# Will this change to a Trainium2 kernel pass its check?

The kernel runs 3 model parts in a row (gptneo, yuan, nllbd) on the 8 cores of one Trainium2 chip. It is written with Tile and Bass and kept as a source tree under src/, which a build step joins into one file. The check builds it, runs it in the instruction-level simulator with the race detector on, and compares the outputs with a reference. The source before the change passes.

## The change

~~~diff
--- a/src/nllbd/load.py
+++ b/src/nllbd/load.py
@@ -14,7 +14,7 @@
     out = [(k.at["mem"][:, :, :], k.ins["nllbd_mem"][:, :].rearrange("(p a) c -> p a c", a=3), None)]
     return out + [(k.at[n][:, :, :], tiles(k, n), None) for n in ("w_ck", "w_cv")]
 def loads(k):
-    out = [(k.at["w_att"][:, i, :, :], tiles(k, n), ("sc_pe", 2)) for i, n in enumerate(("w_q", "w_k", "w_v", "w_cq"))]
+    out = [(k.at["w_att"][:, i, :, :], tiles(k, n), ("got_mix", 16)) for i, n in enumerate(("w_q", "w_k", "w_v", "w_cq"))]
     for u, n, gate in ((0, "w_o", "got_y1"), (1, "w_co", "got_mix3")):
         src = k.ins[f"nllbd_{n}"][:, :].rearrange("(t p) n -> p t n", p=128)
         out += [(k.at["w_out"][:, u, t : t + 2, :], src[:, t : t + 2, :], (gate, 16)) for t in (0, 2, 4, 6)]
--- a/src/schedule.py
+++ b/src/schedule.py
@@ -20,7 +20,9 @@
     stream.batch(k, "small", load.small(k), k.act)
     stream.feed(k, 0, load.up(k) + load.down(k) + nllbd_load.memory(k))
     stream.feed(k, yuan.W_LOADS, yuan_load.projections(k), ahead=2)
-    stream.feed(k, yuan.KEY_LOADS, yuan_load.keys(k) + yuan_load.values(k))
+    keys_values = yuan_load.keys(k) + yuan_load.values(k)
+    stream.feed(k, yuan.KEY_LOADS, keys_values[:4], ahead=2)
+    stream.feed(k, yuan.KEY_LOADS + 4, keys_values[4:])
     stream.feed(k, nllbd.ATT_LOADS, nllbd_load.loads(k))
     consts.make(k)
     norm.emit(k)
@@ -65,7 +67,6 @@
     )
     merge.emit(k, 0, at["mixes3"], "got_mix3", [x])
     nllbd_norm.emit(k, 1, banks, [("merge_pe", 1), ("merge_pe", 2)])
-    merge.split(k)
     nllbd_project.cross(k)
     k.pe.wait_ge(sem["proj_act"], 3)
     vc = [at["vc"][:, j * 128 : j * 128 + 128] for j in range(3)]
@@ -73,6 +74,7 @@
         k, 1, at["qct"][:, :], at["kct"][:, :], vc, nllbd_vectors.own(k, "b_cv"), at["mixtc"][:, :], at["mixesc"][:, :, :],
         "got_mixc",
     )
+    merge.split(k)
     k.pe.wait_ge(sem["split"], 2)
     merge.emit(k, 1, at["mixesc"], "got_mixc", [at["x2hi"], at["x2lo"]])
     nllbd_norm.emit(k, 2, banks, [("merge_pe", 3), ("merge_pe", 4)])
--- a/src/yuan/load.py
+++ b/src/yuan/load.py
@@ -8,7 +8,7 @@
     return out
 def keys(k):
     past = blocks(k.ins["yuan_k_past"])
-    return [(k.at["kv"][:, n : n + 2, :], past[:, n : n + 2, :], None if n else ("got_y0t", 16)) for n in range(0, 32, 2)]
+    return [(k.at["kv"][:, n : n + 2, :], past[:, n : n + 2, :], ("got_y0t", 16) if n == 8 else None) for n in range(0, 32, 2)]
 def values(k):
     past = blocks(k.ins["yuan_v_past"])
     return [(k.at["kv"][:, n : n + 2, :], past[:, n : n + 2, :], ("kt_pe", n + 2)) for n in range(0, 32, 2)]
~~~

## Review

The change moves gates in src/nllbd/load.py and src/yuan/load.py; in src/schedule.py it splits the feed of keys and values, with ahead=2 for the first four loads, and moves merge.split later. Which files make up src/, so that the stream queue, the memory placement and the semaphores can be found?

~~~text
$ wc -l src/*
    1 src/NAME
  206 src/build.py
   73 src/common/arena.py
   11 src/common/bias.py
   30 src/common/consts.py
    6 src/common/exchange.py
   13 src/common/kit.py
   17 src/common/names.py
   19 src/common/norms.py
   11 src/common/pe.py
    3 src/common/softmax.py
   11 src/common/stream.py
    5 src/common/vectors.py
   14 src/gptneo/config.py
   27 src/gptneo/down.py
   33 src/gptneo/finish.py
   25 src/gptneo/load.py
   35 src/gptneo/norm.py
   33 src/gptneo/up.py
   13 src/main.py
   44 src/nllbd/attend.py
   18 src/nllbd/config.py
   21 src/nllbd/finish.py
   23 src/nllbd/load.py
   32 src/nllbd/memory.py
   29 src/nllbd/merge.py
   42 src/nllbd/mlp.py
   25 src/nllbd/norm.py
   33 src/nllbd/project.py
   25 src/nllbd/vectors.py
   95 src/schedule.py
   19 src/yuan/config.py
   21 src/yuan/keys.py
   20 src/yuan/load.py
   20 src/yuan/output.py
   30 src/yuan/project.py
   42 src/yuan/rotate.py
   17 src/yuan/scores.py
   38 src/yuan/soft.py
   25 src/yuan/values.py
   15 src/yuan/vectors.py
 1220 total
~~~

The listing shows 41 files, among them src/common/stream.py, src/common/arena.py and src/schedule.py. In what order does src/schedule.py issue the feeds, the phases and the waits, and what does it do around merge.split?

~~~text
$ cat -n src/schedule.py | sed -n '1,80p'
1	from src.common import bias, consts, exchange, pe, stream
2	from src.gptneo import down, finish, load, norm, up
3	from src.nllbd import attend, memory, merge, mlp, project as nllbd_project
4	from src.nllbd import config as nllbd
5	from src.nllbd import finish as nllbd_finish
6	from src.nllbd import load as nllbd_load
7	from src.nllbd import norm as nllbd_norm
8	from src.nllbd import vectors as nllbd_vectors
9	from src.yuan import keys, output, project, rotate, scores, soft, values, vectors
10	from src.yuan import config as yuan
11	from src.yuan import load as yuan_load
12	def store(k):
13	    flat = [k.at[f"y{i}_all"][:, :, :].rearrange("p a c -> p (a c)") for i in range(3)]
14	    for f in range(4):
15	        k.act.dma_start(k.outs[0][f::4, :], flat[0][32 * f : 32 * f + 32, :])
16	    k.sp.dma_start(k.outs[2][:, :], flat[2])
17	    k.sp.dma_start(k.outs[1][:, :], flat[1])
18	def gptneo_layer(k):
19	    stream.batch(k, "rows", load.rows(k), k.act)
20	    stream.batch(k, "small", load.small(k), k.act)
21	    stream.feed(k, 0, load.up(k) + load.down(k) + nllbd_load.memory(k))
22	    stream.feed(k, yuan.W_LOADS, yuan_load.projections(k), ahead=2)
23	    stream.feed(k, yuan.KEY_LOADS, yuan_load.keys(k) + yuan_load.values(k))
24	    stream.feed(k, nllbd.ATT_LOADS, nllbd_load.loads(k))
25	    consts.make(k)
26	    norm.emit(k)
27	    stream.batch(k, "cos", yuan_load.small(k), k.pool)
28	    stream.batch(k, "small3", nllbd_load.small(k), k.pool)
29	    consts.later(k)
30	    up.emit(k)
31	    down.emit(k)
32	    vectors.emit(k)
33	    nllbd_vectors.emit(k)
34	    finish.emit(k)
35	    memory.emit(k)
36	def yuan_layer(k):
37	    project.emit(k)
38	    rotate.emit(k)
39	    bias.make(k)
40	    consts.causal(k, nllbd.NEG)
41	    stream.batch(k, "w_o", yuan_load.w_o(k), k.pool)
42	    exchange.gather(k, k.at["y0_all"][:, :, :], k.at["y0"][:, :], "got_y0")
43	    for n in range(34):
44	        if n < 32:
45	            keys.emit(k, n)
46	        if n >= 2:
47	            scores.emit(k, n - 2)
48	    soft.emit(k)
49	    values.emit(k)
50	    output.emit(k)
51	def nllbd_layer(k):
52	    at, sem = k.at, k.sem
53	    x = at["y1_all"][:, 0:4, :].rearrange("p a c -> p (a c)")
54	    banks = [k.bank[4][:, :], k.bank[5][:, :]]
55	    pe.warm(k, 0, 10, at["w_o"][:, 0:2, :].rearrange("p t n -> p (t n)"))
56	    k.pe.wait_ge(sem["got_y1"], exchange.ALL)
57	    k.pe.wait_ge(sem["causal"], 2)
58	    nllbd_norm.emit(k, 0, [x[:, 0:512], x[:, 512:1024]], [("got_y1", exchange.ALL)] * 2)
59	    nllbd_project.own(k)
60	    k.pe.wait_ge(sem["proj_act"], 2)
61	    k.pe.wait_ge(sem["proj_dve"], 1)
62	    attend.emit(
63	        k, 0, at["qkt"][:, 0:128], at["qkt"][:, 128:256], [at["v3"]], nllbd_vectors.own(k, "b_v"),
64	        at["mixt3"][:, :], at["mixes3"][:, :, :], "got_mix3",
65	    )
66	    merge.emit(k, 0, at["mixes3"], "got_mix3", [x])
67	    nllbd_norm.emit(k, 1, banks, [("merge_pe", 1), ("merge_pe", 2)])
68	    merge.split(k)
69	    nllbd_project.cross(k)
70	    k.pe.wait_ge(sem["proj_act"], 3)
71	    vc = [at["vc"][:, j * 128 : j * 128 + 128] for j in range(3)]
72	    attend.emit(
73	        k, 1, at["qct"][:, :], at["kct"][:, :], vc, nllbd_vectors.own(k, "b_cv"), at["mixtc"][:, :], at["mixesc"][:, :, :],
74	        "got_mixc",
75	    )
76	    k.pe.wait_ge(sem["split"], 2)
77	    merge.emit(k, 1, at["mixesc"], "got_mixc", [at["x2hi"], at["x2lo"]])
78	    nllbd_norm.emit(k, 2, banks, [("merge_pe", 3), ("merge_pe", 4)])
79	    merge.keep(k)
80	    nllbd_finish.own_columns(k)
~~~

Lines 21 to 24 issue the feeds, ahead of the phases; lines 66 to 79 put merge.split before nllbd_project.cross and wait on sem split before the second merge. How do stream.feed and stream.batch in src/common/stream.py pick the queue, the semaphore and the ahead wait for each load?

~~~text
$ cat -n src/common/stream.py | sed -n '1,11p'
1	from src.common.names import LOAD, RING
2	def feed(k, first, loads, ahead=4):
3	    for i, (dst, src, gate) in enumerate(loads, first):
4	        if gate:
5	            k.sp.wait_ge(k.sem[gate[0]], gate[1])
6	        if i >= ahead:
7	            k.sp.wait_ge(k.sem[f"ring{(i - ahead) % RING}"], LOAD * ((i - ahead) // RING + 1))
8	        k.sp.dma_start(dst, src).then_inc(k.sem[f"ring{i % RING}"], LOAD)
9	def batch(k, sem, loads, engine):
10	    for dst, src in loads:
11	        engine.dma_start(dst, src).then_inc(k.sem[sem], 16)
~~~

In src/common/stream.py the sp queue waits the gate, then the ring semaphore of the load that lies ahead places back, then issues. The destinations of the loads are tiles kv, w_att and w_out among others. Where does src/common/arena.py place these tiles, and which other tiles lie on the same bytes?

~~~text
$ cat -n src/common/arena.py | sed -n '1,73p'
1	from math import prod
2	from src.common.names import BF16, F32
3	BASE, END = 16512, 229344
4	A = BASE
5	B = A + 65536
6	D = B + 65536
7	E = D + 24576
8	LANES = (
9	    (A, 65536, (("w_up", [128, 16, 1024], BF16), ("w_down", [128, 8, 2048], BF16))),
10	    (B + 40960, 24576, (
11	        ("x", [128, 2048], BF16), ("h", [128, 2048], BF16), ("ht", [128, 16, 128], BF16),
12	        ("hidt", [128, 8, 128], BF16), ("part", [128, 8, 256], BF16), ("parts", [128, 8, 256], BF16),
13	        ("b_up", [1, 1024], BF16),
14	    )),
15	    (B + 40960, 512, (("y0sq", [128, 256], BF16),)),
16	    (A, 65536, (("kv", [128, 32, 1024], BF16),)),
17	    (B, 65536, (("kt", [128, 32, 1024], BF16),)),
18	    (B, 2048, (("gb3", [6, 1024], BF16),)),
19	    (D, 24576, (("w_qkv", [128, 3, 8, 512], BF16),)),
20	    (B + 2048, 38912, (
21	        ("mem", [128, 3, 1024], BF16), ("memt", [128, 8, 384], BF16), ("w_ck", [128, 8, 128], BF16), ("w_cv", [128, 8, 128], BF16),
22	        ("gb_rows", [32, 128], BF16), ("x_own", [128, 256], BF16),
23	    )),
24	    (D, 24576, (("pick", [8, 8, 128], BF16), ("causal", [128, 128], BF16))),
25	    (B, 65536, (
26	        ("w_att", [128, 4, 8, 128], BF16), ("w_out", [128, 2, 8, 1024], BF16), ("w_up3", [128, 8, 512], BF16),
27	        ("w_down3", [128, 4, 1024], BF16),
28	    )),
29	    (A, 65536, (
30	        ("h3", [128, 1024], BF16), ("ht3", [128, 8, 128], BF16), ("stats3", [128, 2, 6], F32), ("mv3", [128, 2], F32),
31	        ("rstd3", [128, 1], F32), ("qkt", [128, 256], BF16), ("qct", [128, 128], BF16), ("v3", [128, 128], BF16),
32	        ("p3", [128, 2, 384], BF16), ("inv3", [128, 2, 128], BF16), ("pt3", [128, 2, 384], BF16), ("shift3", [128, 2], F32),
33	        ("tot3", [128, 2], F32), ("mixt3", [128, 128], BF16), ("mixtc", [128, 128], BF16), ("x2hi", [128, 1024], BF16), ("x2lo", [128, 1024], BF16),
34	        ("x3", [128, 1024], F32), ("hidt3", [128, 512], BF16), ("part3", [128, 8, 128], BF16), ("x3_own", [128, 128], F32),
35	        ("y2", [128, 128], BF16),
36	    )),
37	    (E, 8192, (*((f"turn{i}", [128, 256], F32) for i in (1, 2, 3, 4)),)),
38	    (E, 8192, (
39	        ("p0", [128, 128], F32), ("p1", [128, 128], F32), ("pn", [128, 256], BF16), ("pt", [128, 256], BF16),
40	        ("pd", [128, 8, 256], BF16),
41	    )),
42	    (E, 8192, (("y1_all", [128, 8, 256], BF16),)),
43	    (E + 8192, 16384, (("spread", [128, 8, 1024], BF16),)),
44	    (E + 8192, 16384, (
45	        ("mixes3", [128, 8, 128], BF16), ("mixesc", [128, 8, 128], BF16), ("parts3", [128, 8, 128], BF16),
46	        ("y2_all", [128, 8, 128], BF16),
47	    )),
48	    (E + 24576, END - E - 24576, (
49	        ("ident", [128, 128], BF16), ("perm", [128, 128], BF16), ("unperm", [128, 128], BF16), ("ones", [1, 128], BF16), ("mhalf", [128, 1], F32),
50	        ("gb", [128, 32], F32), ("b_down", [1, 256], BF16),
51	        ("g_next", [1, 256], BF16), ("turns", [1, 192], BF16), ("g_next32", [128, 2], F32), ("stats", [128, 4, 6], F32), ("mv", [128, 2], F32),
52	        ("rstd", [128, 1], F32), ("y0", [128, 256], BF16),
53	        ("msg0", [128, 129], F32), ("msgs0", [128, 8, 129], F32), ("y0_all", [128, 8, 256], BF16),
54	        ("w_o", [128, 16, 256], BF16), ("cos", [128, 128], F32), ("sin", [128, 64], F32),
55	        ("ms", [128, 1], F32), ("rs", [128, 1], F32), ("q16", [128, 256], BF16), ("v16", [128, 256], BF16),
56	        ("s_new", [128, 2], F32), ("p_new", [128, 2], F32), ("shift", [128, 2], F32), ("sum", [128, 2], F32), ("tot", [128, 2], F32),
57	        ("own8", [128, 8], F32), ("rsq", [128, 1], F32), ("diag0", [128, 128], BF16), ("diag1", [128, 128], BF16),
58	        ("mixt", [128, 256], BF16), ("mixes", [128, 8, 256], BF16), ("y1", [128, 256], BF16),
59	        ("gb3f", [128, 6, 8], F32), ("own3t", [128, 7], F32), ("up3t", [128, 4], F32),
60	        ("kct", [128, 384], BF16), ("vc", [128, 384], BF16), ("own3", [7, 128], BF16), ("wide3", [2, 1024], BF16), ("up3", [4, 128], BF16),
61	    )),
62	)
63	def spots():
64	    out = {}
65	    for base, room, tensors in LANES:
66	        at = base
67	        for name, shape, dtype in tensors:
68	            out[name] = (at, shape, dtype)
69	            at += -(-prod(shape[1:]) * (4 if dtype == F32 else 2) // 32) * 32
70	        assert at <= base + room, (tensors[0][0], at - base, room)
71	    return out
72	def place(nc, name, offset, shape, dtype):
73	    return nc.alloc_sbuf_tensor_at(name, shape, dtype, offset=offset)
~~~

kv lies at A over w_up and w_down, and the first four key loads lose the got_y0t gate. Hazards: kv over w_up, split's banks and engine order. Are the up and down loads gated in src/gptneo/load.py?

~~~text
$ cat -n src/gptneo/load.py | sed -n '1,25p'
1	from concourse import bass
2	from src.gptneo import config
3	SMALL = 4
4	def up(k):
5	    w = k.ins["gptneo_w_up"][:, :].rearrange("(t p) n -> p t n", p=128)
6	    out = [(k.at["x"][:, :], k.ins["gptneo_x"][:, :], None)]
7	    return out + [(k.at["w_up"][:, t : t + 2, :], w[:, t : t + 2, :], None) for t in range(0, 16, 2)]
8	def down(k):
9	    w = k.ins["gptneo_w_down"][:, :].rearrange("(t p) n -> p t n", p=128)
10	    return [(k.at["w_down"][:, j, :], w[:, j, :], None) for j in range(8)]
11	def rows(k):
12	    g, b = k.ins["gptneo_g_m"][:], k.ins["gptneo_b_m"][:]
13	    return [
14	        (k.at["gb_rows"][0:16, :], g.rearrange("(t p) -> t p", p=128)),
15	        (k.at["gb_rows"][16:32, :], b.rearrange("(t p) -> t p", p=128)),
16	    ]
17	def small(k):
18	    pid = k.act.partition_id()
19	    x = k.ins["gptneo_x"][:, bass.ds(pid * config.COLS, config.COLS)]
20	    return [
21	        (k.at["b_up"][:, :], k.ins["gptneo_b_up"][:].unsqueeze(0)),
22	        (k.at["b_down"][:, :], k.ins["gptneo_b_down"][:].unsqueeze(0)),
23	        (k.at["g_next"][:, :], k.ins["yuan_g_a"][:].unsqueeze(0)),
24	        (k.at["x_own"][:, :], x),
25	    ]
~~~

The load list of src/gptneo/load.py is printed above. In what order, and behind which ring waits, do the PE instructions in src/gptneo/up.py read w_up, and which semaphore do they raise?

~~~text
$ cat -n src/gptneo/up.py | sed -n '1,33p'
1	from src.common.names import ACT, LOAD, RING
2	from src.gptneo import config
3	from src.gptneo.load import SMALL
4	def emit(k):
5	    at, sem = k.at, k.sem
6	    for t in range(16):
7	        i = config.UP_LOADS + t // 2
8	        k.pe.wait_ge(sem[f"ring{i % RING}"], LOAD * (i // RING + 1))
9	        if t // 4 % 2 == 0:
10	            k.pe.wait_ge(sem["n1_act"], t // 8 * 4 + t % 4 + 1)
11	        else:
12	            k.pe.wait_ge(sem["n1_dve"], 12 + t // 8 * 4 + t % 4 + 1)
13	        for j in range(8):
14	            k.pe.matmul(
15	                k.bank[4 + j // 4][:, j % 4 * 128 : j % 4 * 128 + 128],
16	                at["w_up"][:, t, j * 128 : j * 128 + 128], at["ht"][:, t, :],
17	                start=t == 0 and j % 4 == 0, stop=False, skip_group_check=True,
18	            )
19	    k.pe.wait_ge(sem["small"], 16 * SMALL)
20	    for j in range(8):
21	        mm = k.pe.matmul(
22	            k.bank[4 + j // 4][:, j % 4 * 128 : j % 4 * 128 + 128],
23	            at["b_up"][:, j * 128 : j * 128 + 128], at["ones"][:, :],
24	            start=False, stop=j % 4 == 3, skip_group_check=True,
25	        )
26	        if j % 4 == 3:
27	            mm.then_inc(sem["up_pe"], 1)
28	    for half in range(2):
29	        k.act.wait_ge(sem["up_pe"], half + 1)
30	        k.act.activation(
31	            at["hidt"][:, 4 * half : 4 * half + 4, :], k.bank[4 + half][:, :].rearrange("p (j n) -> p j n", j=4),
32	            ACT.Gelu_apprx_tanh,
33	        ).then_inc(sem["up_act"], 1)
~~~

The readers of w_up decide whether the ungated key loads can overwrite it early. The loads pass the gate got_y0t before the change. Where in src/ are got_y0t, got_mix, sc_pe, split, ring, W_LOADS, KEY_LOADS and ATT_LOADS set or waited for?

~~~text
$ grep -rnE 'got_y0t|got_mix\b|"got_mix"|sc_pe|split|ring|W_LOADS|KEY_LOADS|ATT_LOADS|_LOADS' src
src/gptneo/down.py:7:        i = config.DOWN_LOADS + j
src/gptneo/down.py:8:        k.pe.wait_ge(sem[f"ring{i % RING}"], LOAD * (i // RING + 1))
src/gptneo/norm.py:6:    k.dve.wait_ge(sem["ring0"], LOAD)
src/gptneo/config.py:5:X_LOADS = 0
src/gptneo/config.py:6:UP_LOADS = 1
src/gptneo/config.py:7:DOWN_LOADS = 9
src/gptneo/config.py:8:END_LOADS = 17
src/gptneo/up.py:7:        i = config.UP_LOADS + t // 2
src/gptneo/up.py:8:        k.pe.wait_ge(sem[f"ring{i % RING}"], LOAD * (i // RING + 1))
src/gptneo/finish.py:33:    exchange.gather(k, at["msgs0"][:, :, :], at["msg0"][:, :], "got_y0t")
src/nllbd/config.py:1:from src.gptneo.config import END_LOADS as MEM_LOADS
src/nllbd/config.py:2:from src.yuan.config import LAST_LOADS
src/nllbd/config.py:6:ATT_LOADS = LAST_LOADS
src/nllbd/config.py:7:O_LOADS = LAST_LOADS + 4, LAST_LOADS + 8
src/nllbd/config.py:8:UP_LOADS = LAST_LOADS + 12
src/nllbd/config.py:9:DOWN_LOADS = LAST_LOADS + 14
src/nllbd/mlp.py:6:    for i in range(config.UP_LOADS, config.UP_LOADS + 4):
src/nllbd/mlp.py:7:        k.pe.wait_ge(sem[f"ring{i % RING}"], LOAD * (i // RING + 1))
src/nllbd/project.py:5:    for i in range(config.ATT_LOADS, config.ATT_LOADS + 4):
src/nllbd/project.py:6:        k.pe.wait_ge(sem[f"ring{i % RING}"], LOAD * (i // RING + 1))
src/nllbd/merge.py:14:            i = config.O_LOADS[u] + t // 2
src/nllbd/merge.py:16:                k.pe.wait_ge(sem[f"ring{i % RING}"], LOAD * (i // RING + 1))
src/nllbd/merge.py:19:def split(k):
src/nllbd/merge.py:23:        k.act.activation(at["x2hi"][:, cols], k.bank[4 + n][:, :], ACT.Copy).then_inc(sem["split_act"], 1)
src/nllbd/merge.py:24:        k.dve.wait_ge(sem["split_act"], n + 1)
src/nllbd/merge.py:25:        k.dve.tensor_tensor(at["x2lo"][:, cols], k.bank[4 + n][:, :], at["x2hi"][:, cols], OP.subtract).then_inc(sem["split"], 1)
src/nllbd/memory.py:6:    for i in range(config.MEM_LOADS, config.MEM_LOADS + 3):
src/nllbd/memory.py:7:        k.pe.wait_ge(sem[f"ring{i % RING}"], LOAD * (i // RING + 1))
src/nllbd/load.py:17:    out = [(k.at["w_att"][:, i, :, :], tiles(k, n), ("sc_pe", 2)) for i, n in enumerate(("w_q", "w_k", "w_v", "w_cq"))]
src/schedule.py:22:    stream.feed(k, yuan.W_LOADS, yuan_load.projections(k), ahead=2)
src/schedule.py:23:    stream.feed(k, yuan.KEY_LOADS, yuan_load.keys(k) + yuan_load.values(k))
src/schedule.py:24:    stream.feed(k, nllbd.ATT_LOADS, nllbd_load.loads(k))
src/schedule.py:68:    merge.split(k)
src/schedule.py:76:    k.pe.wait_ge(sem["split"], 2)
src/common/stream.py:7:            k.sp.wait_ge(k.sem[f"ring{(i - ahead) % RING}"], LOAD * ((i - ahead) // RING + 1))
src/common/stream.py:8:        k.sp.dma_start(dst, src).then_inc(k.sem[f"ring{i % RING}"], LOAD)
src/common/names.py:6:    *(f"ring{i}" for i in range(RING)),
src/common/names.py:10:    "got_parts", "got_y0t", "got_y0",
src/common/names.py:12:    "sc_pe", "soft_dve", "soft_act", "pv_pe", "mix_act", "w_o", "o_pe", "o_act",
src/common/names.py:13:    "got_mix", "got_y1",
(72 lines in all)
~~~

In src/gptneo/load.py and src/common/stream.py no gate ties sp to the PE reads of w_up in src/gptneo/up.py lines 13 to 18; only got_y0t did, raised in src/gptneo/finish.py line 33. The list was cut off at 40 lines. Where do got_y0t, got_mix, sc_pe and the _LOADS stand in src/yuan?

~~~text
$ grep -rnE 'got_y0t|got_mix|sc_pe|_LOADS|ring' src/yuan
src/yuan/soft.py:11:        k.dve.wait_ge(sem["sc_pe"], h + 1)
src/yuan/config.py:1:from src.gptneo.config import END_LOADS
src/yuan/config.py:5:FIRST = END_LOADS + 3
src/yuan/config.py:6:W_LOADS = FIRST
src/yuan/config.py:7:KEY_LOADS = FIRST + 6
src/yuan/config.py:8:VALUE_LOADS = FIRST + 22
src/yuan/config.py:9:LAST_LOADS = FIRST + 38
src/yuan/output.py:6:    exchange.gather(k, at["mixes"][:, :, :], at["mixt"][:, :], "got_mix")
src/yuan/output.py:11:    k.pe.wait_ge(sem["got_mix"], exchange.ALL)
src/yuan/values.py:8:        i = config.VALUE_LOADS + g // 2
src/yuan/values.py:9:        k.pe.wait_ge(sem[f"ring{i % RING}"], LOAD * (i // RING + 1))
src/yuan/project.py:7:    k.dve.wait_ge(sem["got_y0t"], exchange.ALL)
src/yuan/project.py:17:    k.pe.wait_ge(sem["got_y0t"], exchange.ALL)
src/yuan/project.py:21:            i = config.W_LOADS + 2 * c + t // 8
src/yuan/project.py:23:                k.pe.wait_ge(sem[f"ring{i % RING}"], LOAD * (i // RING + 1))
src/yuan/scores.py:17:            mm.then_inc(sem["sc_pe"], 1)
src/yuan/load.py:11:    return [(k.at["kv"][:, n : n + 2, :], past[:, n : n + 2, :], None if n else ("got_y0t", 16)) for n in range(0, 32, 2)]
src/yuan/keys.py:5:    at, sem, i, bank = k.at, k.sem, config.KEY_LOADS + n // 2, 4 + n % 4
src/yuan/keys.py:6:    k.pe.wait_ge(sem[f"ring{i % RING}"], LOAD * (i // RING + 1))
~~~

The second hazard is split behind attend. How does src/nllbd/merge.py use banks 4 and 5 in emit and split, and on which semaphores do split and keep depend?

~~~text
$ cat -n src/nllbd/merge.py | sed -n '1,29p'
1	from src.common import bias, exchange, pe
2	from src.common.names import ACT, LOAD, OP, RING
3	from src.nllbd import config
4	HALVES = slice(0, 512), slice(512, 1024)
5	def emit(k, u, mixes, arrived, x):
6	    at, sem = k.at, k.sem
7	    for n, cols in enumerate(HALVES):
8	        pairs = [bias.along_columns(k, at["wide3"], u, cols)] + [(at["ident"][:, :], part[:, cols]) for part in x]
9	        pe.chain(k, k.bank[4 + n][:, :], pairs, stop=False)
10	    pe.warm(k, 0, 8 - 2 * u, at["w_o"][:, 0:2, :].rearrange("p t n -> p (t n)"))
11	    k.pe.wait_ge(sem[arrived], exchange.ALL)
12	    for n, cols in enumerate(HALVES):
13	        for t in range(8):
14	            i = config.O_LOADS[u] + t // 2
15	            if n == 0 and t % 2 == 0:
16	                k.pe.wait_ge(sem[f"ring{i % RING}"], LOAD * (i // RING + 1))
17	            mm = pe.chain(k, k.bank[4 + n][:, :], [(mixes[:, t, :], at["w_out"][:, u, t, cols])], start=False, stop=t == 7)
18	        mm.then_inc(sem["merge_pe"], 1)
19	def split(k):
20	    at, sem = k.at, k.sem
21	    for n, cols in enumerate(HALVES):
22	        k.act.wait_ge(sem["merge_pe"], n + 1)
23	        k.act.activation(at["x2hi"][:, cols], k.bank[4 + n][:, :], ACT.Copy).then_inc(sem["split_act"], 1)
24	        k.dve.wait_ge(sem["split_act"], n + 1)
25	        k.dve.tensor_tensor(at["x2lo"][:, cols], k.bank[4 + n][:, :], at["x2hi"][:, cols], OP.subtract).then_inc(sem["split"], 1)
26	def keep(k):
27	    for n, cols in enumerate(HALVES):
28	        k.act.wait_ge(k.sem["merge_pe"], n + 3)
29	        k.act.activation(k.at["x3"][:, cols], k.bank[4 + n][:, :], ACT.Copy).then_inc(k.sem["keep"], 1)
~~~

The split reads banks 4 and 5 on act and dve. Which banks and tiles does src/nllbd/attend.py write in the second call, which split now follows, and which waits does it hold?

~~~text
$ cat -n src/nllbd/attend.py | sed -n '1,44p'
1	from src.common import exchange, pe, softmax
2	from src.common.names import ACT, OP
3	def emit(k, u, qt, kt, values, bias, mixt, mixes, arrived):
4	    at, sem, keys = k.at, k.sem, kt.shape[1]
5	    d, a, p0, d0, a0 = sem["at_dve"], sem["at_act"], 6 * u, 8 * u, 3 * u
6	    banks = (3, 0) if u == 0 else (3, 2)
7	    for h in range(2):
8	        rows, out = slice(64 * h, 64 * h + 64), k.bank[banks[h]][:, 0:keys]
9	        mm = pe.chain(k, out, [(qt[rows, :], kt[rows, :])], stop=u == 1, tile_position=(64 * h, 0))
10	        if u == 0:
11	            mm = pe.chain(k, out, [(at["ident"][:, :], at["causal"][:, :])], start=False)
12	        mm.then_inc(sem["at_pe"], 1)
13	    for h in range(2):
14	        shift, tot, scores = at["shift3"][:, h : h + 1], at["tot3"][:, h : h + 1], k.bank[banks[h]][:, 0:keys]
15	        k.dve.wait_ge(sem["at_pe"], p0 + h + 1)
16	        k.dve.reduce_max(shift, scores, axis=k.x_axis, negate=True).then_inc(d, 1)
17	        k.act.wait_ge(d, d0 + h + 1)
18	        softmax.exp(k, at["p3"][:, h, 0:keys], scores, shift, 1.0, tot, a)
19	    for h in range(2):
20	        tot = at["tot3"][:, h : h + 1]
21	        k.dve.wait_ge(a, a0 + h + 1)
22	        k.dve.reciprocal(tot, tot).then_inc(d, 1)
23	        k.dve.wait_ge(d, d0 + 2 * h + 3)
24	        k.dve.tensor_scalar(at["inv3"][:, h, :], at["ident"][:, :], tot, None, op0=OP.mult).then_inc(d, 1)
25	        k.pe.wait_ge(d, d0 + 2 * h + 4)
26	        for j in range(keys // 128):
27	            tile = k.bank[6 + h][:, j * 128 : j * 128 + 128]
28	            mm = k.pe.matmul(tile, at["p3"][:, h, j * 128 : j * 128 + 128], at["inv3"][:, h, :])
29	        mm.then_inc(sem["at_pe"], 1)
30	    k.act.wait_ge(sem["at_pe"], p0 + 3)
31	    k.act.activation(at["pt3"][:, 0, 0:keys], k.bank[6][:, 0:keys], ACT.Copy).then_inc(a, 1)
32	    k.dve.wait_ge(sem["at_pe"], p0 + 4)
33	    k.dve.tensor_copy(at["pt3"][:, 1, 0:keys], k.bank[7][:, 0:keys]).then_inc(d, 1)
34	    for h in range(2):
35	        if h == 0:
36	            k.pe.wait_ge(a, a0 + 3)
37	        else:
38	            k.pe.wait_ge(d, d0 + 7)
39	        pairs = [(v[:, 64 * h : 64 * h + 64], at["pt3"][:, h, j * 128 : j * 128 + 128]) for j, v in enumerate(values)]
40	        pe.chain(k, k.bank[1][64 * h : 64 * h + 64, 0:128], pairs, tile_position=(0, 64 * h)).then_inc(sem["at_pe"], 1)
41	    k.dve.wait_ge(sem["at_pe"], p0 + 6)
42	    k.dve.tensor_scalar(mixt, k.bank[1][:, 0:128], bias, None, op0=OP.add).then_inc(d, 1)
43	    k.pool.wait_ge(d, d0 + 8)
44	    exchange.gather(k, mixes, mixt, arrived)
~~~

The attend function runs between cross and the new place of split. Which banks does nllbd_project.cross write, and do own and cross wait for the loads at ATT_LOADS?

~~~text
$ cat -n src/nllbd/project.py | sed -n '1,33p'
1	from src.common.names import ACT, LOAD, OP, RING
2	from src.nllbd import config, norm, vectors
3	def own(k):
4	    at, sem = k.at, k.sem
5	    for i in range(config.ATT_LOADS, config.ATT_LOADS + 4):
6	        k.pe.wait_ge(sem[f"ring{i % RING}"], LOAD * (i // RING + 1))
7	    for n, t in enumerate(norm.ORDER):
8	        norm.wait_tile(k, 0, t)
9	        w, h = at["w_att"], at["ht3"][:, t, :]
10	        for c, (lhst, rhs) in enumerate(((w[:, 0, t, :], h), (w[:, 1, t, :], h), (h, w[:, 2, t, :]))):
11	            mm = k.pe.matmul(k.bank[c][:, 0:128], lhst, rhs, start=n == 0, stop=n == 7)
12	            if n == 7:
13	                mm.then_inc(sem["proj_pe"], 1)
14	    k.act.wait_ge(sem["proj_pe"], 1)
15	    k.act.activation(
16	        at["qkt"][:, 0:128], k.bank[0][:, 0:128], ACT.Identity, bias=vectors.own(k, "b_q"), scale=config.SCALE
17	    ).then_inc(sem["proj_act"], 1)
18	    k.dve.wait_ge(sem["proj_pe"], 2)
19	    k.dve.tensor_scalar(
20	        at["qkt"][:, 128:256], k.bank[1][:, 0:128], vectors.own(k, "b_k"), None, op0=OP.add
21	    ).then_inc(sem["proj_dve"], 1)
22	    k.act.wait_ge(sem["proj_pe"], 3)
23	    k.act.activation(at["v3"][:, :], k.bank[2][:, 0:128], ACT.Copy).then_inc(sem["proj_act"], 1)
24	def cross(k):
25	    at, sem = k.at, k.sem
26	    for n, t in enumerate(norm.ORDER):
27	        norm.wait_tile(k, 1, t)
28	        mm = k.pe.matmul(k.bank[0][:, 0:128], at["w_att"][:, 3, t, :], at["ht3"][:, t, :], start=n == 0, stop=n == 7)
29	    mm.then_inc(sem["proj_pe"], 1)
30	    k.act.wait_ge(sem["proj_pe"], 4)
31	    k.act.activation(
32	        at["qct"][:, :], k.bank[0][:, 0:128], ACT.Identity, bias=vectors.own(k, "b_cq"), scale=config.SCALE
33	    ).then_inc(sem["proj_act"], 1)
~~~

Attend and cross name banks 0 to 3, 6 and 7, not split's 4 and 5. Nothing read yet ties the first key loads to the PE reads of w_up. Which lines name sp as the engine, so that every wait standing on the sp queue ahead of the key loads is known?

~~~text
$ grep -rnE '\bsp\b|\.barrier|drain' src
src/schedule.py:16:    k.sp.dma_start(k.outs[2][:, :], flat[2])
src/schedule.py:17:    k.sp.dma_start(k.outs[1][:, :], flat[1])
src/schedule.py:90:        k.sp.wait_ge(k.sem["got_y0"], exchange.ALL)
src/schedule.py:91:        k.sp.wait_ge(k.sem["got_y1"], exchange.ALL)
src/schedule.py:92:        k.sp.wait_ge(k.sem["got_y2"], exchange.ALL)
src/schedule.py:94:            k.sp.clobber_nop([k.sp.lower_ap(k.at[name][:, :, :])])
src/common/kit.py:7:        self.pool, self.sp = tc.nc.gpsimd, tc.nc.sync
src/common/stream.py:5:            k.sp.wait_ge(k.sem[gate[0]], gate[1])
src/common/stream.py:7:            k.sp.wait_ge(k.sem[f"ring{(i - ahead) % RING}"], LOAD * ((i - ahead) // RING + 1))
src/common/stream.py:8:        k.sp.dma_start(dst, src).then_inc(k.sem[f"ring{i % RING}"], LOAD)
~~~

The grep over src/ shows the complete sp list: no line there waits on up_pe or on a reader of w_up. The w_up hazard stays unclosed by any line. Does the check report it as a data race?

## Verdict

1. The change lets key loads n = 0, 2, 4, 6 issue without got_y0t, which now guards n = 8; it moves w_att to got_mix and split behind attend.
2. Memory: arena.py lines 9 and 16 put w_up and kv both at A, each index 1024 BF16 = 2048 bytes. kv blocks 0 to 7 thus cover w_up tiles 0 to 7, which PE reads in up.py lines 14 to 18.
3. Before, got_y0t (finish.py line 33) came near the end of the first layer. Now stream.py lines 4 to 8 leave only ring waits, with ahead = 2: loads 26 to 29 (17 + 3 + 6) wait for loads 24 to 27. The ring shows DMA completion, not PE reads. Feed lines 21 and 22 carry no gates, and the other waits in the sp grep, src/schedule.py lines 90 to 92 on got_y0, got_y1 and got_y2, stand after the feeds. This hazard fires: a write not ordered with the PE reads, a data race.
4. Split reads banks 4 and 5; attend and cross name 0 to 3, 6 and 7; PE still waits for split 2 before the second merge. Closed.
5. PE likely reads w_up earlier in simulated time than key loads land, so an unordered write weighs more than a bad read. The detector's rule of order was not read.

Forecast: data race.

## The check

~~~text
tile_stack_gptneo_yuan_nllbd.py: 39 modules, 1056 lines
E   concourse.bass_interp.WorkerRaceCondition: Worker process crashed during simulation: 1 (exit code 1), 2 (exit code 1), 3 (exit code 1), 4 (exit code 1), 5 (exit code 1), 6 (exit code 1), 7 (exit code 1), 8 (exit code 1)
E   Worker 1 raised bass_rust.RaceCondition: Single-core race (core 0)
E   WRITE(timed_kernel/kv_104) without proper synchronization with prior op READ(timed_kernel/w_up_94) which is PE instruction #18, but this WRITE is only synchronized with PE instructions through #0. The current op is SDMA packets on HWDGE queue of SP (qSPDynamicHW) engines 0,1,2,3,4,5,6,7,8,9,10,11,12,13,14,15 (#26 on engine 0).
E   Prior Instruction I-481 :  PE Matmult wait:S[n1_act]>=1 out=[dt.float32@bank4_set:[[512, 128], [1, 128]]] in=[dt.bfloat16@timed_kernel/ht_98_set:[[2048, 128], [1, 128]], dt.bfloat16@timed_kernel/w_up_94_set:[[16384, 128], [1, 128]]] start_tensor_calc=True stop_tensor_calc=False tile_size=(128, 128) tile_position=(0, 0)  layer=timed_kernel
E   Current Instruction I-260 :  SP DMACopy wait:S[ring0]>=64 out=[dt.bfloat16@timed_kernel/kv_104_set:[[32768, 128], [1024, 2], [1, 1024]]] in=[dt.bfloat16@yuan_k_past_set:[[1024, 128], [131072, 2], [1, 1024]]] queue=qSPDynamicHW mode=Copy oob_is_err=True cce_op=AluOpType.bypass single_packet=False ant_dge_precooked=True  update:S[ring2]+=16 layer=timed_kernel
E   Prior READ AP: PhysicalAccessPattern(ap=[[16384, 128], [1, 128]], offset=0, dtype=dt.bfloat16, dynamic_ap_info=None, memref='timed_kernel/w_up_94', memsetref='timed_kernel/w_up_94_set', shape_register=None, bass_ap=None)
E   Current WRITE AP: PhysicalAccessPattern(ap=[[32768, 128], [1024, 2], [1, 1024]], offset=0, dtype=dt.bfloat16, dynamic_ap_info=None, memref='timed_kernel/kv_104', memsetref='timed_kernel/kv_104_set', shape_register=None, bass_ap=None)
E   Shadow view of prior READ:98
E   Shadow view of current WRITE:9
E   Prior Instruction Traceback:
E     File "test_sim_stack_gptneo_yuan_nllbd.py", line 1161, in test_tile_stack_gptneo_yuan_nllbd
E       _rtest()
E     File "test_sim_stack_gptneo_yuan_nllbd.py", line 867, in test_tile_stack_gptneo_yuan_nllbd
E       _ret = tile_stack_gptneo_yuan_nllbd_kernel(tc, ins, outs)
E     File "src/main.py:13, in tile_stack_gptneo_yuan_nllbd_kernel
E       schedule__run(k)
E     File "src/schedule.py:88, in schedule__run
E       schedule__gptneo_layer(k)
E     File "src/schedule.py:32, in schedule__gptneo_layer
E       gptneo_up__emit(k)
E     File "src/gptneo/up.py:14, in gptneo_up__emit
E       k.pe.matmul(
E   Current Instruction Traceback:
E     File "test_sim_stack_gptneo_yuan_nllbd.py", line 1161, in test_tile_stack_gptneo_yuan_nllbd
E       _rtest()
E     File "test_sim_stack_gptneo_yuan_nllbd.py", line 867, in test_tile_stack_gptneo_yuan_nllbd
E       _ret = tile_stack_gptneo_yuan_nllbd_kernel(tc, ins, outs)
E     File "src/main.py:13, in tile_stack_gptneo_yuan_nllbd_kernel
E       schedule__run(k)
E     File "src/schedule.py:88, in schedule__run
E       schedule__gptneo_layer(k)
E     File "src/schedule.py:24, in schedule__gptneo_layer
E       common_stream__feed(k, yuan_config__KEY_LOADS, keys_values[:4], ahead=2)
E     File "src/common/stream.py:8, in common_stream__feed
E       k.sp.dma_start(dst, src).then_inc(k.sem[f"ring{i % common_names__RING}"], common_names__LOAD)
E   caused by RuntimeError: in instruction I-260: OpDebugInfo(OpDebugInfoData { op_name: None, tensorizer_id: None, filename: Some("tile_stack_gptneo_yuan_nllbd.py"), lineno: Some(179), bass_funcname: Some("common_stream__feed"), kernel_name: Some("test_tile_stack_gptneo_yuan_nllbd:timed_kernel"), 
E   (The other workers' errors are in this exception's `raised`, and on stderr.)
1 failed
~~~

## Finding the cause

The check answered yes: RaceCondition, the kv write of SP against the w_up read of PE at src/gptneo/up.py line 14. A gate must follow those reads. Who raises and who waits on up_pe in src/, and with which counts?

~~~text
$ grep -rnE 'up_pe|"got_y0t"|"got_mix"' src
src/gptneo/up.py:27:            mm.then_inc(sem["up_pe"], 1)
src/gptneo/up.py:29:        k.act.wait_ge(sem["up_pe"], half + 1)
src/gptneo/finish.py:33:    exchange.gather(k, at["msgs0"][:, :, :], at["msg0"][:, :], "got_y0t")
src/nllbd/load.py:17:    out = [(k.at["w_att"][:, i, :, :], tiles(k, n), ("got_mix", 16)) for i, n in enumerate(("w_q", "w_k", "w_v", "w_cq"))]
src/common/names.py:8:    "n1_dve", "n1_pe", "n1_act", "up_pe", "up_act", "down_pe", "down_act", "down_dve",
src/common/names.py:10:    "got_parts", "got_y0t", "got_y0",
src/common/names.py:13:    "got_mix", "got_y1",
src/yuan/output.py:6:    exchange.gather(k, at["mixes"][:, :, :], at["mixt"][:, :], "got_mix")
src/yuan/output.py:11:    k.pe.wait_ge(sem["got_mix"], exchange.ALL)
src/yuan/project.py:7:    k.dve.wait_ge(sem["got_y0t"], exchange.ALL)
src/yuan/project.py:17:    k.pe.wait_ge(sem["got_y0t"], exchange.ALL)
src/yuan/load.py:11:    return [(k.at["kv"][:, n : n + 2, :], past[:, n : n + 2, :], ("got_y0t", 16) if n == 8 else None) for n in range(0, 32, 2)]
~~~

The grep over src/ gives the users of up_pe. The source wait of the got_mix broadcast was left unread before: on which semaphore does pool wait in src/yuan/output.py before the gather?

~~~text
$ cat -n src/yuan/output.py | sed -n '1,20p'
1	from src.common import exchange
2	from src.common.names import ACT
3	def emit(k):
4	    at, sem = k.at, k.sem
5	    k.pool.wait_ge(sem["mix_act"], 1)
6	    exchange.gather(k, at["mixes"][:, :, :], at["mixt"][:, :], "got_mix")
7	    k.pe.wait_ge(sem["w_o"], 16 * 4)
8	    k.pe.wait_ge(sem["qkv_act"], 1)
9	    acc = k.bank[3][:, 0:256]
10	    k.pe.matmul(acc, at["unperm"][:, :], at["y0"][:, :], start=True, stop=False)
11	    k.pe.wait_ge(sem["got_mix"], exchange.ALL)
12	    for t in range(16):
13	        mm = k.pe.matmul(
14	            acc, at["mixes"][:, t // 2, t % 2 * 128 : t % 2 * 128 + 128], at["w_o"][:, t, :], start=False, stop=t == 15
15	        )
16	    mm.then_inc(sem["o_pe"], 1)
17	    k.act.wait_ge(sem["o_pe"], 1)
18	    k.act.activation(at["y1"][:, :], acc, ACT.Copy).then_inc(sem["o_act"], 1)
19	    k.pool.wait_ge(sem["o_act"], 1)
20	    exchange.gather(k, at["y1_all"][:, :, :], at["y1"][:, :], "got_y1")
~~~

The output lines show the wait of pool before the broadcast. What does src/schedule.py hold now at the feeds of keys and values and at merge.split, so that the patch fits the changed text?

~~~text
$ grep -rnE 'stream.feed|keys_values|merge.split|got_y0t' src
src/gptneo/finish.py:33:    exchange.gather(k, at["msgs0"][:, :, :], at["msg0"][:, :], "got_y0t")
src/schedule.py:21:    stream.feed(k, 0, load.up(k) + load.down(k) + nllbd_load.memory(k))
src/schedule.py:22:    stream.feed(k, yuan.W_LOADS, yuan_load.projections(k), ahead=2)
src/schedule.py:23:    keys_values = yuan_load.keys(k) + yuan_load.values(k)
src/schedule.py:24:    stream.feed(k, yuan.KEY_LOADS, keys_values[:4], ahead=2)
src/schedule.py:25:    stream.feed(k, yuan.KEY_LOADS + 4, keys_values[4:])
src/schedule.py:26:    stream.feed(k, nllbd.ATT_LOADS, nllbd_load.loads(k))
src/schedule.py:77:    merge.split(k)
src/common/names.py:10:    "got_parts", "got_y0t", "got_y0",
src/yuan/project.py:7:    k.dve.wait_ge(sem["got_y0t"], exchange.ALL)
src/yuan/project.py:17:    k.pe.wait_ge(sem["got_y0t"], exchange.ALL)
src/yuan/load.py:11:    return [(k.at["kv"][:, n : n + 2, :], past[:, n : n + 2, :], ("got_y0t", 16) if n == 8 else None) for n in range(0, 32, 2)]
~~~

The grep and the listing gave the answer: the sole increment of up_pe is src/gptneo/up.py line 27, and pool waits for mix_act before the got_mix broadcast. Both counts of up_pe follow the w_up matmuls of lines 13 to 18. Does a gate up_pe 2 on the first key load pass the check?

The message names the kv write of SP (I-260, wait ring0 >= 64, update ring2) against the w_up read of the PE matmul in src/gptneo/up.py line 14. src/common/arena.py lines 9 and 16 place w_up and kv both at A. The changed src/yuan/load.py line 11 moved the gate got_y0t from n = 0 to n = 8, so the loads n = 0 to 6, issued by src/schedule.py line 24, wait for ring counts alone, which show finished loads and no PE read. Load 26 waits for load 24: (24 // 8 + 1) x 16 = 64 on ring0. The matmuls that read w_up stand on PE ahead of the two increments of up_pe (src/gptneo/up.py line 27), so a wait for up_pe 2 orders the early loads and leaves them ahead of got_y0t.

~~~diff
--- a/src/yuan/load.py
+++ b/src/yuan/load.py
@@ -8,7 +8,8 @@
     return out
 def keys(k):
     past = blocks(k.ins["yuan_k_past"])
-    return [(k.at["kv"][:, n : n + 2, :], past[:, n : n + 2, :], ("got_y0t", 16) if n == 8 else None) for n in range(0, 32, 2)]
+    gates = {0: ("up_pe", 2), 8: ("got_y0t", 16)}
+    return [(k.at["kv"][:, n : n + 2, :], past[:, n : n + 2, :], gates.get(n)) for n in range(0, 32, 2)]
 def values(k):
     past = blocks(k.ins["yuan_v_past"])
     return [(k.at["kv"][:, n : n + 2, :], past[:, n : n + 2, :], ("kt_pe", n + 2)) for n in range(0, 32, 2)]
~~~

The check likely passes: SP waits for up_pe 2 before load 26, so kv blocks 0 to 7 are written after the w_up reads, and the loads from n = 8 on keep got_y0t. No cycle is expected, since up needs loads 1 to 8, which SP issues earlier.

~~~text
tile_stack_gptneo_yuan_nllbd.py: 39 modules, 1057 lines
Relative error of output 0 in the simulator: 2.730e-03
Relative error of output 1 in the simulator: 3.980e-03
Relative error of output 2 in the simulator: 6.561e-03
1 passed
~~~

## Why

In src/common/arena.py, w_up and kv both start at A, so kv blocks 0 to 7 cover w_up tiles 0 to 7. The change moved the gate got_y0t in src/yuan/load.py from n = 0 to n = 8, leaving the first four key loads on the SP queue with ring waits alone. Those counts show finished loads, not finished PE reads. The check raised RaceCondition: the kv write against the w_up read of the matmul in src/gptneo/up.py line 14. Adding only the gate up_pe 2 at n = 0, whose increments follow those matmuls on PE, passed with the w_att gate and the moved merge.split kept, which isolates the cause.

In this kernel, kv loads over w_up held when the first stood behind got_y0t or up_pe 2, and failed behind ring counts alone.

Read before the verdict: src/schedule.py:1-80, src/common/stream.py:1-11, src/common/arena.py:1-73, src/gptneo/load.py:1-25, src/gptneo/up.py:1-33, src/nllbd/merge.py:1-29, src/nllbd/attend.py:1-44, src/nllbd/project.py:1-33.
